# Will this change to a Trainium2 kernel pass its check?

The kernel runs 3 model parts in a row (w2v, aftf, olmo1) on the 8 cores of one Trainium2 chip. It is written with Tile and Bass and kept as a source tree under src/, which a build step joins into one file. The check builds it, runs it in the instruction-level simulator with the race detector on, and compares the outputs with a reference. The source before the change passes.

## The change

~~~diff
--- a/src/aftf/enter.py
+++ b/src/aftf/enter.py
@@ -8,7 +8,7 @@
     with section(K, "enter_aftf") as s:
         ready = norms.mean_var(s, nc, sc)
         s.dve.wait(norms.rstd(s, nc, sc, EPS, a["power"][0:64, 0:1], ready))
-        s.dve.tick(norms.normalize(nc, a["zg2"][:, :], x[:, :], sc))
+        s.pool.wait(s.dve.tick(norms.normalize(nc, a["zg2"][:, :], x[:, :], sc)))
         s.pool.tick(nc.gpsimd.tensor_tensor(out=a["xC"][:, :], in0=x[:, :], in1=a["bo2"][:, :], op=ALU.add))
         s.last(s.dve, x, a["zg2"], a["stg2"])
         s.last(s.pool, x, a["xC"], a["bo2"], a["power"])
--- a/src/aftf/plan.py
+++ b/src/aftf/plan.py
@@ -3,9 +3,9 @@
 PLAN = {
     "pos": (42 * KB, (128, 4, 512), BF16, 6, 9),
     "nearT": (156 * KB + 256, (128, 1280), BF16, 0, 10),
-    "wq2": (22 * KB, (128, 8, 128), BF16, 8, 10),
-    "wk2": (24 * KB, (128, 8, 128), BF16, 8, 10),
-    "wv2": (20 * KB, (128, 8, 128), BF16, 8, 10),
+    "wq2": (22 * KB, (128, 8, 128), BF16, 6, 10),
+    "wk2": (24 * KB, (128, 8, 128), BF16, 6, 10),
+    "wv2": (20 * KB, (128, 8, 128), BF16, 6, 10),
     "wup2": (26 * KB, (128, 8, 512), BF16, 8, 14),
     "wdn2": (34 * KB, (128, 4, 1024), BF16, 8, 14),
     "wo2": (70 * KB, (128, 8, 1024), BF16, 8, 12),
@@ -30,7 +30,7 @@
     "bo2": (199 * KB, (64, 1024), BF16, 5, 8),
     "bd2": (201 * KB, (64, 1024), BF16, 5, 15),
     "vec2": (197 * KB + 160, (128, 40), F32, 0, 15),
-    "rows2": (32 * KB + 256, (1, 4992), BF16, 1, 7),
+    "rows2": (32 * KB + 256, (1, 4992), BF16, 0, 5),
     "stg2": (197 * KB + 512, (128, 3, 16), F32, 4, 15),
     "negmax": (198 * KB + 512, (128, 8), F32, 0, 10),
     "bkrow": (198 * KB + 128, (1, 128), BF16, 0, 10),
--- a/src/olmo1/plan.py
+++ b/src/olmo1/plan.py
@@ -1,7 +1,7 @@
 from src.common.types import BF16, F32
 KB = 1024
 AT = {"gate00": 0, "gate01": 8, "up00": 46, "up01": 54, "gate10": 16, "gate11": 86, "up10": 8, "up11": 54}
-SPAN = {"gate00": (3, 15), "up00": (3, 15), "gate01": (3, 12), "up01": (3, 11), "gate10": (13, 16), "up10": (13, 16), "gate11": (13, 16), "up11": (12, 16)}
+SPAN = {"gate00": (3, 15), "up00": (3, 15), "gate01": (3, 6), "up01": (3, 6), "gate10": (13, 16), "up10": (8, 16), "gate11": (13, 16), "up11": (8, 16)}
 DOWN = {"dn00": (70, 13), "dn01": (78, 13), "dn10": (165, 16), "dn11": (26, 16)}
 PLAN = {
     **{n: (o * KB, (128, 8, 512), BF16, *SPAN[n]) for n, o in AT.items()},
--- a/src/schedule.py
+++ b/src/schedule.py
@@ -29,7 +29,7 @@
     load.entered(K)
     consts.make(K)
     qkv.zeros(K)
-    load_(K, "late_rows", load.late_rows(K))
+    load_(K, "late_rows", load.late_rows(K) + aftf_load.rows(K))
     K.read_rank()
     with exchange.round_of(K, 6, "h0_1", "mixA_d", "mixB_d", "hA_d", "pA_d0", "pA_d1"):
         w2v_enter.rows_first(K)
@@ -38,46 +38,47 @@
         rest = qkv.Rest(K, load.project(K) + load.kept(K) + load.after(K) + load.up(K))
         attend.steps(K, both, 12, rest, head=lambda s: w2v_enter.tiles(K, s))
         scatter(K, "mixA_d", "mixA_s")
-        attend.steps(K, both, 5, rest, kept=attend.FLIPS)
-        project.matmuls(K, A, aftf_load.rows(K) + olmo1_load.gate_up(K, "up00"))
+        attend.steps(K, both, 5, rest, kept=attend.FLIPS, loads=olmo1_load.gate_up(K, "up00", "up01"))
+        project.matmuls(K, A, olmo1_load.gate_up(K, "gate00", "gate01"))
         project.statistics(K, A)
+        aftf_load.columns(K)
         project.norm(K, A)
         project.columns(K, A)
         gather(K, "hA_d", "hA_s")
         project.bias(K, A)
-        attend.steps(K, both, 7, rest)
+        attend.steps(K, both, 7)
         tables.load(K, ACTF.Gelu_apprx_tanh)
-        mlp.run(K, A, range(4), loads=load.down(K) + olmo1_load.vectors(K) + aftf_load.positions(K) + olmo1_load.gate_up(K, "up01"))
-        mlp.run(K, A, downs=range(4))
+        olmo1_load.cast(K)
+        fold = olmo1_fold.Fold(K, 0)
+        olmo1_fold.steps(K, fold)
+        mlp.run(K, A, range(4), loads=load.down(K) + aftf_load.positions(K) + aftf_load.early(K) + aftf_load.after(K))
+        mlp.run(K, A, downs=range(4), dve=False)
         scatter(K, "pA_d0", "pA_s0")
-        mlp.run(K, A, downs=range(4, 8))
+        mlp.run(K, A, downs=range(4, 8), dve=False)
         pA = scatter(K, "pA_d1", "pA_s1", later=True)
         attend.steps(K, both, 4)
-        aftf_load.columns(K)
         pA()
         scatter(K, "mixB_d", "mixB_s")
     with exchange.round_of(K, 5, "x1_d", "hB_d", "mix2_d", "h2_d0", "h2_d1"):
-        finish.run(K, A, ("stg2", 0), aftf_load.early(K) + aftf_load.after(K))
+        finish.run(K, A, ("stg2", 0), olmo1_load.gate_up(K, "up11", "up10"))
         enter.run(K, a["yA"])
         project.columns(K, aftf_groups.ENTER)
         x1 = gather(K, "x1_d", "x1_s", later=True)
         project.matmuls(K, B)
         near.weigh(K)
         project.statistics(K, B)
+        near.flip(K)
         project.norm(K, B)
         project.columns(K, B)
-        near.flip(K)
-        olmo1_load.cast(K)
         x1()
         gather(K, "hB_d", "hB_s")
         project.bias(K, B)
-        warm.run(K, 5)
-        mix.run(K, aftf_load.late(K) + olmo1_load.gate_up(K, "gate00"))
+        mix.run(K, aftf_load.late(K))
         scatter(K, "mix2_d", "mix2_s")
-        fold = olmo1_fold.Fold(K, 0)
+        fold = olmo1_fold.Fold(K, 1)
         olmo1_fold.steps(K, fold, 8)
         mlp.run(K, B, (0, 1))
-        project.matmuls(K, P, aftf_load.mlp(K) + olmo1_load.gate_up(K, "gate01"))
+        project.matmuls(K, P, aftf_load.mlp(K))
         project.statistics(K, P)
         project.norm(K, P)
         mlp.run(K, B, (2,))
@@ -85,11 +86,10 @@
             project.columns(K, p)
             gather(K, p.hd, p.h)
         project.bias(K, P)
-        olmo1_fold.steps(K, fold)
         mlp.run(K, B, (3,), (0, 1), dve=False)
     with exchange.round_of(K, 7, "p2_0_d0", "p2_0_d1", "z3_d", "pB_d0", "pB_d1", "y0_root", "y1_root0"):
         stores.send_stripes(K, a["y0_root"], w2v.A.stripes, a["yA"])
-        mlp.run(K, C, range(4), range(4), loads=olmo1_load.gate_up(K, "up11", "up10", "gate10"))
+        mlp.run(K, C, range(4), range(4), loads=olmo1_load.gate_up(K, "gate10"))
         scatter(K, "p2_0_d0", "p2_0_s0")
         mlp.run(K, C, downs=range(4, 8))
         scatter(K, "p2_0_d1", "p2_0_s1")
@@ -103,7 +103,7 @@
         mlp.run(K, D, range(4))
         down.residual(K)
         tables.load(K, ACTF.Silu)
-        olmo1_fold.steps(K, olmo1_fold.Fold(K, 1))
+        olmo1_fold.steps(K, fold)
         warm.run(K, 3)
         z3()
         scatter(K, "pB_d0", "pB_s0")
--- a/src/w2v/attend.py
+++ b/src/w2v/attend.py
@@ -114,12 +114,14 @@
         step = nc.vector.tensor_scalar(out=dst, in0=src, scalar1=a["vec1"][:, BV : BV + 1], scalar2=None, op0=ALU.add)
     s.last(s.dve, mixed, a["vec1"], a.pair[2])
     return s.dve.tick(step)
-def steps(K, attend, n, rest=None, kept=FLIPS[:1], head=None):
+def steps(K, attend, n, rest=None, kept=FLIPS[:1], head=None, loads=()):
     with section(K, f"attend{attend.i}") as s:
         if head:
             head(s)
         attend.into(s)
-        for _ in range(n):
+        for i in range(n):
             attend.step(rest)
+            if i == 0:
+                K.stream.put(K, s, loads, (s.pe, s.pe.n))
     assert len(attend.copied) == len(attend.flipped) or attend.flipped[-1][1] in kept, "the transposes of a paused unit would be lost"
 
--- a/src/w2v/plan.py
+++ b/src/w2v/plan.py
@@ -3,7 +3,7 @@
 PLAN = {
     **{f"xt{t}": ((46 + 2 * t) * KB, (128, 1024), BF16, 0, 0) for t in range(5)},
     "xe1": (56 * KB, (80, 1024), BF16, 0, 0),
-    "sq": (33 * KB, (128, 4, 1024), BF16, 0, 0),
+    "sq": (147 * KB + 512, (128, 4, 1024), BF16, 0, 0),
     "h0_s": (58 * KB, (128, 8, 80), BF16, 0, 1),
     "h0_0": (0, (128, 8, 640), BF16, 0, 2),
     "h0_1": (10 * KB, (128, 8, 640), BF16, 0, 2),
--- a/src/w2v/qkv.py
+++ b/src/w2v/qkv.py
@@ -38,8 +38,8 @@
 def parity(cols, odd):
     return cols.rearrange("p (i two) -> p i two", two=2)[:, :, odd]
 class Rest:
-    CHUNKS = {2: (1, 1), 3: (1, 1), 4: (1, 1), 5: (2, 1), 6: (1, 1), 7: (1, 0), 12: (3, 0), 13: (0, 1), 14: (0, 1), 15: (0, 1)}
-    WARM = {0: 3, 1: 7, 7: 1, 9: 2, 10: 3, 13: 2, 14: 2, 15: 2, 16: 3, **{i: 3 for i in range(17, 24)}}
+    CHUNKS = {2: (2, 1), 3: (2, 1), 4: (2, 1), 5: (2, 1), 12: (3, 0), 13: (0, 1), 14: (0, 1), 15: (0, 1)}
+    WARM = {0: 3, 1: 7, 6: 2, 7: 2, 9: 2, 10: 3, 13: 2, 14: 2, 15: 2, 16: 5}
     NEEDS = (5, 11, 12)
     def __init__(self, K, loads):
         self.K, self.h0, self.h1, self.marks, self.loads = K, K.A["h0_0"], K.A["h0_1"], [], loads
@@ -53,7 +53,7 @@
         if not place and i in self.NEEDS:
             s.pe.wait(*self.marks)
         if place == 2 and i in self.WARM:
-            bank = 7 if 7 < i < 12 or i > 16 else 5
+            bank = 7 if 5 < i < 12 else 5
             s.pe.wait(*self.free[bank])
             warm.matmuls(K, K.A.bank(bank), self.WARM[i])
             s.last(s.pe, K.A["ident"], K.A.pair[bank // 2])
~~~

## Review

Nothing has been read yet. This call opens src/schedule.py to learn the order of phases around the moved loads, folds and rounds: which sections stand where before the change?

~~~text
$ cat -n src/schedule.py | sed -n '1,80p'
1	from src.aftf import enter, mix, near
2	from src.aftf import groups as aftf_groups
3	from src.aftf import load as aftf_load
4	from src.aftf import plan as aftf_plan
5	from src.common import arena, consts, exchange, finish, mlp, project, stores, tables, warm
6	from src.common.context import Kernel
7	from src.common.types import ACTF
8	from src.olmo1 import down, gateup
9	from src.olmo1 import enter as olmo1_enter
10	from src.olmo1 import fold as olmo1_fold
11	from src.olmo1 import load as olmo1_load
12	from src.olmo1 import plan as olmo1_plan
13	from src.w2v import attend, load, qkv
14	from src.w2v import enter as w2v_enter
15	from src.w2v import config as w2v
16	from src.w2v import plan as w2v_plan
17	from src.w2v.groups import GROUP
18	PLAN = {**consts.PLAN, **w2v_plan.PLAN, **aftf_plan.PLAN, **olmo1_plan.PLAN}
19	def run(tc, ins, outs):
20	    nc = tc.nc
21	    with nc.sbuf_tensor("arena", [128, arena.SIZE // 4], arena.F32) as slab:
22	        K = Kernel(tc, ins, outs, arena.Arena(nc, slab, PLAN))
23	        with tc.manual_schedule():
24	            stages(K)
25	def stages(K):
26	    a, load_ = K.A, K.stream.issue
27	    A, B, (C, D), P = GROUP["A"], GROUP["B"], aftf_groups.STRIPES, aftf_groups.PROJECT
28	    load_(K, "first", load.first(K))
29	    load.entered(K)
30	    consts.make(K)
31	    qkv.zeros(K)
32	    load_(K, "late_rows", load.late_rows(K))
33	    K.read_rank()
34	    with exchange.round_of(K, 6, "h0_1", "mixA_d", "mixB_d", "hA_d", "pA_d0", "pA_d1"):
35	        w2v_enter.rows_first(K)
36	        gather(K, "h0_1", "h0_s")
37	        both = attend.Attend(K, (w2v.A, w2v.B))
38	        rest = qkv.Rest(K, load.project(K) + load.kept(K) + load.after(K) + load.up(K))
39	        attend.steps(K, both, 12, rest, head=lambda s: w2v_enter.tiles(K, s))
40	        scatter(K, "mixA_d", "mixA_s")
41	        attend.steps(K, both, 5, rest, kept=attend.FLIPS)
42	        project.matmuls(K, A, aftf_load.rows(K) + olmo1_load.gate_up(K, "up00"))
43	        project.statistics(K, A)
44	        project.norm(K, A)
45	        project.columns(K, A)
46	        gather(K, "hA_d", "hA_s")
47	        project.bias(K, A)
48	        attend.steps(K, both, 7, rest)
49	        tables.load(K, ACTF.Gelu_apprx_tanh)
50	        mlp.run(K, A, range(4), loads=load.down(K) + olmo1_load.vectors(K) + aftf_load.positions(K) + olmo1_load.gate_up(K, "up01"))
51	        mlp.run(K, A, downs=range(4))
52	        scatter(K, "pA_d0", "pA_s0")
53	        mlp.run(K, A, downs=range(4, 8))
54	        pA = scatter(K, "pA_d1", "pA_s1", later=True)
55	        attend.steps(K, both, 4)
56	        aftf_load.columns(K)
57	        pA()
58	        scatter(K, "mixB_d", "mixB_s")
59	    with exchange.round_of(K, 5, "x1_d", "hB_d", "mix2_d", "h2_d0", "h2_d1"):
60	        finish.run(K, A, ("stg2", 0), aftf_load.early(K) + aftf_load.after(K))
61	        enter.run(K, a["yA"])
62	        project.columns(K, aftf_groups.ENTER)
63	        x1 = gather(K, "x1_d", "x1_s", later=True)
64	        project.matmuls(K, B)
65	        near.weigh(K)
66	        project.statistics(K, B)
67	        project.norm(K, B)
68	        project.columns(K, B)
69	        near.flip(K)
70	        olmo1_load.cast(K)
71	        x1()
72	        gather(K, "hB_d", "hB_s")
73	        project.bias(K, B)
74	        warm.run(K, 5)
75	        mix.run(K, aftf_load.late(K) + olmo1_load.gate_up(K, "gate00"))
76	        scatter(K, "mix2_d", "mix2_s")
77	        fold = olmo1_fold.Fold(K, 0)
78	        olmo1_fold.steps(K, fold, 8)
79	        mlp.run(K, B, (0, 1))
80	        project.matmuls(K, P, aftf_load.mlp(K) + olmo1_load.gate_up(K, "gate01"))
~~~

The schedule lists the order, and line 50 issues olmo1_load.vectors, which the change drops there without adding it elsewhere in the shown lines. Now src/olmo1/load.py: what does vectors load, and what does cast read?

~~~text
$ cat -n src/olmo1/load.py | sed -n '1,70p'
1	def vectors(K):
2	    t = K.A["vec3_b"]
3	    return [(t, t[:, :].rearrange("p (h k) -> p h k", h=2), K.ins["olmo1_g_m"][:].rearrange("(h p k) -> p h k", h=2, k=8))]
4	def cast(K):
5	    K.nc.gpsimd.tensor_copy(K.A["vec3"][:, :], K.A["vec3_b"][:, :])
6	def gate_up(K, *names):
7	    loads = []
8	    for n in names:
9	        c, h, src = int(n[-2]), int(n[-1]), K.ins["olmo1_w_" + n[:-2]]
10	        rows = src[1024 * h : 1024 * h + 1024, 512 * c : 512 * c + 512]
11	        loads.append((K.A[n], K.A[n][:, :, :], rows.rearrange("(p k) n -> p k n", k=8)))
12	    return loads
13	def down(K, *names):
14	    loads = []
15	    for n in names:
16	        c, j = int(n[-2]), int(n[-1])
17	        rows = K.ins["olmo1_w_down"][512 * c : 512 * c + 512, :].rearrange("(p j) n -> p j n", j=4)
18	        for half in (slice(0, 1024), slice(1024, 2048)):
19	            loads.append((K.A[n], K.A[n][:, :, half], rows[:, 2 * j : 2 * j + 2, half]))
20	    return loads
~~~

The schedule shows one use of olmo1_load.vectors at line 50. This call looks over the whole of src for the name vectors: who else issues those loads?

~~~text
$ grep -rnE 'vectors|vec3' src
src/olmo1/plan.py:25:    "vec3": (197 * KB + 320, (128, 16), F32, 0, 15),
src/olmo1/plan.py:26:    "vec3_b": (197 * KB + 384, (128, 16), BF16, 0, 5),
src/olmo1/fold.py:17:        high, g, t = a[f"{w}{self.c}1"], a["vec3"], a[f"ft{self.c}{self.i % 3}"]
src/olmo1/fold.py:23:        low, g, t = a[f"{w}{self.c}0"], a["vec3"], a[f"ft{self.c}{(self.i - 1) % 3}"]
src/olmo1/load.py:1:def vectors(K):
src/olmo1/load.py:2:    t = K.A["vec3_b"]
src/olmo1/load.py:5:    K.nc.gpsimd.tensor_copy(K.A["vec3"][:, :], K.A["vec3_b"][:, :])
src/schedule.py:50:        mlp.run(K, A, range(4), loads=load.down(K) + olmo1_load.vectors(K) + aftf_load.positions(K) + olmo1_load.gate_up(K, "up01"))
src/aftf/load.py:2:from src.common import vectors
src/aftf/load.py:8:    return [vectors.row(K, "rows2", "aftf_" + n, c) for n, c in ROW.items()]
src/aftf/load.py:11:    with section(K, "vectors_aftf") as s:
src/aftf/load.py:13:        s.dve.wait(s.pe.tick(vectors.flip(K, ps, a["rows2"], COLUMNS)))
src/w2v/enter.py:1:from src.common import norms, vectors, warm
src/w2v/enter.py:14:        columns = s.pe.tick(vectors.flip(K, early, a["rows0"], EARLY_COLUMNS))
src/w2v/enter.py:25:        columns = s.pe.tick(vectors.flip(K, late, a["rows1"], LATE_COLUMNS))
src/w2v/load.py:2:from src.common import vectors
src/w2v/load.py:14:    v = {n: vectors.row(K, "rows0", "w2v_" + n, c) for n, c in EARLY.items()}
src/w2v/load.py:23:    return [vectors.row(K, "rows1", "w2v_" + n, c) for n, c in LATE.items()] + [vectors.row(K, "bo1", "w2v_b_o", 0)]
~~~

Line 50 is the single caller of olmo1_load.vectors, and the change removes it, so vec3_b at 197 KB + 384 has a reader in cast and no visible load. Other hazards: reused bytes of sq, rows2, wq2 and the gate tiles; warm bank 7; queue order. The arena is imported from src/common at schedule line 5, and plan entries hold two last numbers whose meaning was not shown. This call opens src/common/arena.py: how does it place tiles and refuse overlaps?

~~~text
$ cat -n src/common/arena.py | sed -n '1,80p'
1	from src.common.types import BF16, F32
2	SIZE = 207 * 1024
3	PAIRS = 4
4	ROOT = {"y0_root": [1280, 1024], "y1_root0": [256, 1024], "y1_root1": [256, 1024], "y2_root0": [256, 1536], "y2_root1": [256, 512]}
5	def width(shape, dtype):
6	    n = 4 if dtype == F32 else 2
7	    for d in shape[1:]:
8	        n *= d
9	    return n
10	def check(plan):
11	    rows = [(o, o + width(s, t), a, b, n) for n, (o, s, t, a, b) in plan.items()]
12	    for i, (lo, hi, a, b, n) in enumerate(rows):
13	        assert hi <= SIZE and lo % 32 == 0, f"{n} ends at {hi}"
14	        for lo2, hi2, a2, b2, n2 in rows[:i]:
15	            assert hi <= lo2 or hi2 <= lo or b < a2 or b2 < a, f"{n} and {n2} share bytes in stages {max(a, a2)}..{min(b, b2)}"
16	class Arena:
17	    def __init__(self, nc, slab, plan):
18	        check(plan)
19	        base = nc.lookup_mloc(slab).addr
20	        self.t = {n: nc.alloc_sbuf_tensor_at(n, list(s), t, offset=base + o) for n, (o, s, t, _, _) in plan.items()}
21	        for name, shape in ROOT.items():
22	            self.t[name] = nc.dram_tensor(name, shape, BF16)
23	        self.pair = [nc.alloc_psum_tensor(f"pair{i}", [128, 2, 512], F32) for i in range(PAIRS)]
24	    def __getitem__(self, name):
25	        return self.t[name]
26	    def bank(self, i):
27	        return self.pair[i // 2][:, i % 2, :]
28	    def half(self, i):
29	        return self.pair[i // 2][:, i % 2, :].bitcast(BF16)
~~~

arena.py lines 10 to 15 assert that tiles alive in a common stage share no bytes. This call reads the first of the plans: what does src/w2v/plan.py hold?

~~~text
$ cat -n src/w2v/plan.py | sed -n '1,57p'
1	from src.common.types import BF16, F32
2	KB = 1024
3	PLAN = {
4	    **{f"xt{t}": ((46 + 2 * t) * KB, (128, 1024), BF16, 0, 0) for t in range(5)},
5	    "xe1": (56 * KB, (80, 1024), BF16, 0, 0),
6	    "sq": (33 * KB, (128, 4, 1024), BF16, 0, 0),
7	    "h0_s": (58 * KB, (128, 8, 80), BF16, 0, 1),
8	    "h0_0": (0, (128, 8, 640), BF16, 0, 2),
9	    "h0_1": (10 * KB, (128, 8, 640), BF16, 0, 2),
10	    "wq1": (121 * KB, (128, 8, 128), BF16, 0, 2),
11	    "wk1": (123 * KB, (128, 8, 128), BF16, 0, 2),
12	    "wv1": (125 * KB, (128, 8, 128), BF16, 0, 2),
13	    "vT": (190 * KB, (128, 640), BF16, 1, 2),
14	    "qA": (135 * KB, (128, 512), BF16, 0, 6),
15	    "qB": (136 * KB, (128, 768), BF16, 0, 6),
16	    "kT0": (137 * KB + 512, (128, 1280), BF16, 0, 5),
17	    "kT1": (159 * KB, (128, 1280), BF16, 0, 5),
18	    "v": (140 * KB, (128, 10, 128), BF16, 0, 6),
19	    "p0": (142 * KB + 512, (128, 640), BF16, 2, 6),
20	    "p1": (142 * KB + 1792, (128, 640), BF16, 2, 6),
21	    "p2": (142 * KB + 3072, (128, 640), BF16, 2, 6),
22	    "p3": (142 * KB + 4352, (128, 640), BF16, 2, 6),
23	    **{f"pT{i}": ((181 * KB, 147 * KB + 512)[i // 2] + 4480 * (i % 2), (128, 5, 448), BF16, 2, 6) for i in range(4)},
24	    "wo1": (70 * KB, (128, 8, 1024), BF16, 0, 7),
25	    "wup1": (86 * KB, (128, 8, 512), BF16, 0, 9),
26	    "wdn1": (94 * KB, (128, 4, 1024), BF16, 0, 11),
27	    "xA": (102 * KB, (64, 1024), F32, 0, 8),
28	    "xB": (106 * KB, (96, 1024), F32, 0, 13),
29	    "xAb": (110 * KB, (64, 1024), BF16, 0, 5),
30	    "xBb": (195 * KB, (96, 1024), BF16, 0, 9),
31	    "mixA_s": (114 * KB, (128, 8, 64), BF16, 2, 4),
32	    "mixA_d": (115 * KB, (128, 8, 64), BF16, 0, 4),
33	    "mixB_s": (116 * KB, (128, 8, 96), BF16, 3, 7),
34	    "mixB_d": (117 * KB + 512, (128, 8, 96), BF16, 0, 7),
35	    "hA_s": (121 * KB, (128, 8, 64), BF16, 4, 6),
36	    "hB_s": (122 * KB, (128, 8, 96), BF16, 7, 9),
37	    "hA_d": (127 * KB, (128, 8, 512), BF16, 0, 6),
38	    "hB_d": (143 * KB, (128, 8, 768), BF16, 7, 9),
39	    "hidA": (159 * KB, (128, 4, 512), BF16, 6, 6),
40	    "hidB": (159 * KB, (128, 4, 768), BF16, 9, 11),
41	    **{f"pA_s{h}": (165 * KB + 4096 * h, (128, 8, 256), BF16, 6, 8) for h in range(2)},
42	    **{f"pA_d{h}": (173 * KB + 4096 * h, (128, 8, 256), BF16, 0, 8) for h in range(2)},
43	    **{f"pB_s{h}": (181 * KB + 6144 * h, (128, 8, 384), BF16, 11, 13) for h in range(2)},
44	    **{f"pB_d{h}": (143 * KB + 6144 * h, (128, 8, 384), BF16, 11, 13) for h in range(2)},
45	    "yA": (193 * KB, (64, 1024), BF16, 8, 10),
46	    "yB": (195 * KB, (96, 1024), BF16, 13, 14),
47	    "rows0": (22 * KB, (1, 2304), BF16, 0, 0),
48	    "rows1": (27 * KB, (1, 2688), BF16, 0, 1),
49	    "vec0": (198 * KB + 576, (128, 18), F32, 0, 2),
50	    "vec1": (197 * KB, (128, 40), F32, 0, 13),
51	    "bo1": (66 * KB, (1, 1024), BF16, 0, 7),
52	    "bd1": (68 * KB, (96, 1024), BF16, 0, 13),
53	    "st1": (62 * KB + 512, (128, 6, 16), F32, 0, 1),
54	    "stg1": (197 * KB + 768, (128, 2, 16), F32, 4, 13),
55	    "att1": (63 * KB, (128, 24, 4), F32, 2, 6),
56	    "zg": (64 * KB, (96, 1024), BF16, 4, 7),
57	}
~~~

The call before reads the w2v plan. This one opens src/aftf/plan.py, where wq2, wk2, wv2 and rows2 change stages: which bytes and stages do its tiles take?

~~~text
$ cat -n src/aftf/plan.py | sed -n '1,37p'
1	from src.common.types import BF16, F32
2	KB = 1024
3	PLAN = {
4	    "pos": (42 * KB, (128, 4, 512), BF16, 6, 9),
5	    "nearT": (156 * KB + 256, (128, 1280), BF16, 0, 10),
6	    "wq2": (22 * KB, (128, 8, 128), BF16, 8, 10),
7	    "wk2": (24 * KB, (128, 8, 128), BF16, 8, 10),
8	    "wv2": (20 * KB, (128, 8, 128), BF16, 8, 10),
9	    "wup2": (26 * KB, (128, 8, 512), BF16, 8, 14),
10	    "wdn2": (34 * KB, (128, 4, 1024), BF16, 8, 14),
11	    "wo2": (70 * KB, (128, 8, 1024), BF16, 8, 12),
12	    "x1_s": (123 * KB + 512, (128, 8, 64), BF16, 8, 10),
13	    "x1_d": (135 * KB, (128, 8, 512), BF16, 7, 10),
14	    "heT": (62 * KB, (128, 512), BF16, 10, 10),
15	    "hvT": (63 * KB, (128, 512), BF16, 10, 10),
16	    "sig": (64 * KB, (128, 512), BF16, 10, 10),
17	    "heN": (65 * KB, (128, 4, 128), BF16, 10, 10),
18	    "hvN": (66 * KB, (128, 4, 128), BF16, 10, 10),
19	    "rden": (114 * KB, (128, 512), F32, 10, 10),
20	    "mix2_s": (119 * KB, (128, 8, 64), BF16, 10, 12),
21	    "mix2_d": (120 * KB, (128, 8, 64), BF16, 10, 12),
22	    "xC": (110 * KB, (64, 1024), F32, 8, 15),
23	    "zg2": (205 * KB, (64, 1024), BF16, 8, 15),
24	    **{f"h2_s{h}": (124 * KB + 512 + 512 * h, (128, 8, 32), BF16, 12, 14) for h in range(2)},
25	    **{f"h2_d{h}": ((127 + 4 * h) * KB, (128, 8, 256), BF16, 10, 14) for h in range(2)},
26	    **{f"hid2_{h}": ((155 + 2 * h) * KB, (128, 4, 256), BF16, 14, 14) for h in range(2)},
27	    **{f"p2_{h}_s{j}": ((165 + 8 * h + 2 * j) * KB, (128, 8, 128), BF16, 14, 15) for h in range(2) for j in range(2)},
28	    **{f"p2_{h}_d{j}": ((169 + 8 * h + 2 * j) * KB, (128, 8, 128), BF16, 10, 15) for h in range(2) for j in range(2)},
29	    "y2": (42 * KB, (64, 1024), BF16, 15, 17),
30	    "bo2": (199 * KB, (64, 1024), BF16, 5, 8),
31	    "bd2": (201 * KB, (64, 1024), BF16, 5, 15),
32	    "vec2": (197 * KB + 160, (128, 40), F32, 0, 15),
33	    "rows2": (32 * KB + 256, (1, 4992), BF16, 1, 7),
34	    "stg2": (197 * KB + 512, (128, 3, 16), F32, 4, 15),
35	    "negmax": (198 * KB + 512, (128, 8), F32, 0, 10),
36	    "bkrow": (198 * KB + 128, (1, 128), BF16, 0, 10),
37	}
~~~

The vec3_b placement at 197 KB + 384 was shown by the grep. This call opens src/olmo1/plan.py in full: which bytes do the fold tiles and the down tiles take, and in what stages?

~~~text
$ cat -n src/olmo1/plan.py | sed -n '1,27p'
1	from src.common.types import BF16, F32
2	KB = 1024
3	AT = {"gate00": 0, "gate01": 8, "up00": 46, "up01": 54, "gate10": 16, "gate11": 86, "up10": 8, "up11": 54}
4	SPAN = {"gate00": (3, 15), "up00": (3, 15), "gate01": (3, 12), "up01": (3, 11), "gate10": (13, 16), "up10": (13, 16), "gate11": (13, 16), "up11": (12, 16)}
5	DOWN = {"dn00": (70, 13), "dn01": (78, 13), "dn10": (165, 16), "dn11": (26, 16)}
6	PLAN = {
7	    **{n: (o * KB, (128, 8, 512), BF16, *SPAN[n]) for n, o in AT.items()},
8	    **{n: (o * KB, (128, 2, 2048), BF16, since, 17) for n, (o, since) in DOWN.items()},
9	    **{f"ft0{i}": ((16 + i) * KB, (128, 512), BF16, 6, 12) for i in range(3)},
10	    **{f"ft1{i}": ((102 + i) * KB, (128, 512), BF16, 9, 16) for i in range(3)},
11	    "z3_s": (67 * KB, (128, 8, 32), BF16, 15, 16),
12	    "z3_d": (135 * KB, (128, 8, 256), BF16, 11, 16),
13	    **{f"hid3_s{q}": ((62 + q) * KB, (128, 2, 256), BF16, 16, 17) for q in range(4)},
14	    "sg0": (193 * KB, (128, 256), F32, 16, 16),
15	    "sg1": (194 * KB, (128, 256), F32, 16, 16),
16	    "y1T": (66 * KB, (128, 256), BF16, 15, 17),
17	    "p3_s0": (102 * KB, (128, 8, 384), BF16, 17, 17),
18	    "p3_s1": (114 * KB, (128, 8, 128), BF16, 17, 17),
19	    "p3_d0": (127 * KB, (128, 8, 384), BF16, 16, 17),
20	    "p3_d1": (133 * KB, (128, 8, 128), BF16, 16, 17),
21	    "y3T0": (67 * KB, (128, 384), BF16, 17, 17),
22	    "y3T1": (66 * KB + 512, (128, 128), BF16, 17, 17),
23	    "y3_0": (121 * KB, (32, 1536), BF16, 17, 17),
24	    "y3_1": (124 * KB, (32, 512), BF16, 17, 17),
25	    "vec3": (197 * KB + 320, (128, 16), F32, 0, 15),
26	    "vec3_b": (197 * KB + 384, (128, 16), BF16, 0, 5),
27	}
~~~

The grep placed readers of vec3 at src/olmo1/fold.py lines 17 and 23. This call opens the file: on which engines does the fold run, and what does it read, write and wait for?

~~~text
$ cat -n src/olmo1/fold.py | sed -n '1,37p'
1	from src.common.section import section
2	from src.common.types import ALU
3	class Fold:
4	    def __init__(self, K, c):
5	        self.K, self.c, self.i, self.scaled, self.added = K, c, 0, [], []
6	        self.todo = [(w, k) for w in ("up", "gate") for k in range(8)]
7	    def into(self, s):
8	        self.s = s
9	    def step(self):
10	        if self.i < len(self.todo):
11	            self.scaled.append(self.scale(*self.todo[self.i]))
12	        if 0 < self.i <= len(self.todo):
13	            self.add(*self.todo[self.i - 1])
14	        self.i += 1
15	    def scale(self, w, k):
16	        s, a, nc = self.s, self.K.A, self.K.nc
17	        high, g, t = a[f"{w}{self.c}1"], a["vec3"], a[f"ft{self.c}{self.i % 3}"]
18	        s.last(s.dve, high, g, t)
19	        s.dve.wait(*self.added[-2:-1])
20	        return s.dve.tick(nc.vector.tensor_scalar(out=t[:, :], in0=high[:, k, :], scalar1=g[:, 8 + k : 9 + k], scalar2=None, op0=ALU.mult))
21	    def add(self, w, k):
22	        s, a, nc = self.s, self.K.A, self.K.nc
23	        low, g, t = a[f"{w}{self.c}0"], a["vec3"], a[f"ft{self.c}{(self.i - 1) % 3}"]
24	        s.dve.wait(self.scaled[self.i - 1])
25	        s.last(s.dve, low, g, t)
26	        w_, gain = low[:, k, :], g[:, k : k + 1]
27	        step = nc.vector.scalar_tensor_tensor(out=w_, in0=w_, scalar=gain, in1=t[:, :], op0=ALU.mult, op1=ALU.add)
28	        self.added.append(s.dve.tick(step))
29	def steps(K, fold, n=None):
30	    left = len(fold.todo) + 1 - fold.i
31	    n = left if n is None else min(n, left)
32	    if not n:
33	        return
34	    with section(K, f"fold{fold.c}{fold.i}") as s:
35	        fold.into(s)
36	        for _ in range(n):
37	            fold.step()
~~~

Spans in the three plans read keep moved tiles apart: sq takes 147.5 to 155.5 KB, rows2 32.25 to 42 KB. The fold reads vec3. Open: the Rest chunks and warm banks. This call reads src/w2v/qkv.py: are chunks complete before NEEDS?

~~~text
$ cat -n src/w2v/qkv.py | sed -n '1,80p'
1	from src.common import warm
2	from src.common.types import ACTF, ALU
3	from src.w2v.config import BLOCK
4	from src.w2v.load import BK, BQ
5	def features(K, ps, w, cols):
6	    for k in range(8):
7	        step = K.nc.tensor.matmul(ps, lhsT=K.A[w][:, k, :], rhs=cols(k), start=k == 0, stop=k == 7)
8	    return step
9	def values(K, ps, cols):
10	    for k in range(8):
11	        step = K.nc.tensor.matmul(ps, lhsT=cols(k), rhs=K.A["wv1"][:, k, :], start=k == 0, stop=k == 7)
12	    return step
13	def zeros(K):
14	    for e in range(2):
15	        K.nc.gpsimd.memset(K.A[f"kT{e}"][64 - 64 * e : 128 - 64 * e, :], 0.0)
16	def keys(K, s, clock, c, n, ps, full):
17	    nc = K.nc
18	    clock.wait(full)
19	    for e in range(2):
20	        kT, rows = K.A[f"kT{e}"], slice(64 * e, 64 * e + 64)
21	        out, bias = kT[rows, c : c + n], K.A["vec0"][rows, BK : BK + 1]
22	        if clock is s.act:
23	            step = nc.scalar.activation(out=out, in_=ps[rows, :], func=ACTF.Identity, bias=bias)
24	        else:
25	            step = nc.vector.tensor_scalar(out=out, in0=ps[rows, :], scalar1=bias, scalar2=None, op0=ALU.add)
26	        s.last(clock, kT, K.A["vec0"])
27	    return clock.tick(step)
28	def queries(K, s, g, c, n, ps, full):
29	    q, b = K.A["q" + g], K.A["vec0"][:, BQ : BQ + 1]
30	    s.dve.wait(full)
31	    s.last(s.dve, q, K.A["vec0"])
32	    return s.dve.tick(K.nc.vector.tensor_scalar(out=q[:, c : c + n], in0=ps, scalar1=b, scalar2=0.125, op0=ALU.add, op1=ALU.mult))
33	def valued(K, s, clock, t, n, ps, full):
34	    clock.wait(full)
35	    s.last(clock, K.A["v"])
36	    copy = K.nc.scalar.copy if clock is s.act else K.nc.vector.tensor_copy
37	    return clock.tick(copy(K.A["v"][:, t : t + n, :], ps.rearrange("p (t f) -> p t f", f=128)))
38	def parity(cols, odd):
39	    return cols.rearrange("p (i two) -> p i two", two=2)[:, :, odd]
40	class Rest:
41	    CHUNKS = {2: (1, 1), 3: (1, 1), 4: (1, 1), 5: (2, 1), 6: (1, 1), 7: (1, 0), 12: (3, 0), 13: (0, 1), 14: (0, 1), 15: (0, 1)}
42	    WARM = {0: 3, 1: 7, 7: 1, 9: 2, 10: 3, 13: 2, 14: 2, 15: 2, 16: 3, **{i: 3 for i in range(17, 24)}}
43	    NEEDS = (5, 11, 12)
44	    def __init__(self, K, loads):
45	        self.K, self.h0, self.h1, self.marks, self.loads = K, K.A["h0_0"], K.A["h0_1"], [], loads
46	        self.free = {5: [], 7: []}
47	        self.pieces = self.all()
48	    def go(self, s, i, place):
49	        K, self.s = self.K, s
50	        n = self.CHUNKS.get(i, (0, 0))[place] if place < 2 else 0
51	        for _ in range(n):
52	            next(self.pieces)
53	        if not place and i in self.NEEDS:
54	            s.pe.wait(*self.marks)
55	        if place == 2 and i in self.WARM:
56	            bank = 7 if 7 < i < 12 or i > 16 else 5
57	            s.pe.wait(*self.free[bank])
58	            warm.matmuls(K, K.A.bank(bank), self.WARM[i])
59	            s.last(s.pe, K.A["ident"], K.A.pair[bank // 2])
60	    def project(self, bank, cols, w, tokens, by, block=1):
61	        ps = self.K.A.bank(bank)[:, cols]
62	        self.s.pe.wait(*self.free[bank])
63	        for k in range(8):
64	            step = self.K.nc.tensor.matmul(ps, lhsT=self.K.A[w][:, k, :], rhs=tokens(k), start=k == 0, stop=k == 7)
65	            if k < 7 and k % by == by - 1:
66	                yield
67	        self.full = self.s.pe.tick(step)
68	        self.s.last(self.s.pe, self.K.A[w], self.K.A[f"h0_{block}"])
69	    def ready(self, bank, mark):
70	        self.free[bank] = [mark]
71	        self.s.last(mark[0], self.K.A.pair[bank // 2])
72	        self.marks.append(mark)
73	    def all(self):
74	        K, h0, h1 = self.K, self.h0, self.h1
75	        first, rest = (lambda k: h1[:, :, 80 * k : 80 * k + 64]), (lambda k: h1[:, :, 80 * k + 64 : 80 * k + 80])
76	        five, seven = K.A.bank(5), K.A.bank(7)
77	        yield from self.project(7, slice(0, 512), "wk1", first, 2)
78	        K.stream.put(K, self.s, self.loads, self.full)
79	        self.ready(7, keys(K, self.s, self.s.act, BLOCK, 512, seven, self.full))
80	        yield
~~~

The cast reads vec3_b, whose load disappears. This call searches the Tile library for unwritten memory: does the scheduler refuse a read of a tensor that nothing has written?

~~~text
$ grep -rnE 'uninit|unwritten|never written|not written|read before|without (a )?writ' lib/concourse
(library or docs, not printed)
~~~

A runtime option check_uninitialized_reads defaults to true in lib/concourse/timeline_sim.py line 176 and bass_interp_rust.pyi lines 453 to 465. This call reads the last part of qkv.py: how many pieces does Rest yield, and in which bank order?

~~~text
$ cat -n src/w2v/qkv.py | sed -n '80,115p'
80	        yield
81	        yield from self.project(5, slice(0, 128), "wk1", rest, 8)
82	        yield
83	        yield from self.project(5, slice(128, 320), "wq1", lambda k: self.some(k, 1), 8)
84	        keys(K, self.s, self.s.dve, BLOCK + 512, 128, five[:, 0:128], self.full)
85	        self.ready(5, queries(K, self.s, "A", 320, 192, five[:, 128:320], self.full))
86	        yield
87	        yield from self.project(7, slice(0, 512), "wv1", first, 2)
88	        self.transposed(7, seven, 0, 512)
89	        yield
90	        yield from self.project(5, slice(0, 128), "wv1", rest, 8)
91	        self.transposed(5, five[:, 0:128], 512, 128)
92	        yield
93	        s, vT, ps = self.s, K.A["vT"], K.A.half(7)[:, 0:640]
94	        s.pe.wait(*self.free[5], *self.free[7])
95	        for t in range(5):
96	            step = K.nc.tensor.transpose(ps[:, 128 * t : 128 * t + 128], vT[:, 128 * t : 128 * t + 128], K.A["ident"][:, :])
97	        s.last(s.pe, vT, K.A["ident"])
98	        s.last(s.act, vT)
99	        self.ready(7, valued(K, s, s.act, 5, 5, ps, s.pe.tick(step)))
100	        yield
101	        yield from self.project(7, slice(0, 320), "wq1", lambda k: parity(h0[:, k, :], 0), 3, block=0)
102	        self.ready(7, queries(K, self.s, "B", 0, 320, seven[:, 0:320], self.full))
103	        yield
104	        yield from self.project(7, slice(0, 192), "wq1", lambda k: self.some(k, 0), 8)
105	        yield
106	        yield from self.project(7, slice(192, 320), "wq1", lambda k: h1[:, 6:8, 80 * k : 80 * k + 64], 8)
107	        yield
108	        yield from self.project(7, slice(320, 448), "wq1", rest, 8)
109	        self.ready(7, queries(K, self.s, "B", 320, 448, seven[:, 0:448], self.full))
110	        yield
111	    def some(self, k, odd):
112	        return self.h1[:, 0:6, 80 * k : 80 * k + 64].rearrange("p r (i two) -> p r i two", two=2)[:, :, :, odd]
113	    def transposed(self, bank, ps, c, n):
114	        self.s.act.wait(self.full)
115	        self.ready(bank, self.s.act.tick(self.K.nc.scalar.copy(self.K.A["vT"][:, c : c + n], ps)))
~~~

The interface line says unwritten bytes raise by default. This call reads lib/concourse/bass_interp_rust.pyi around line 462: does the check hold for SBUF reads by compute engines?

~~~text
$ cat -n lib/concourse/bass_interp_rust.pyi | sed -n '440,475p'
(library or docs, not printed)
~~~

The unwritten source of the cast is the decisive hazard; the other hazards are weighed in the trace. Does the check report that read?

## Verdict

1. The change moves the loads of rows2, up01, gate01, wq2, wk2, wv2, up10 and up11, moves both folds, changes Rest, and drops olmo1_load.vectors from schedule.py line 50.
2. Before, that call filled vec3_b by DMA (olmo1/load.py lines 1 to 3), and the cast (line 5) copied it to vec3. The grep for vectors over src/ shows no other caller, and the change adds none. The cast remains, now ahead of fold 0, so it reads vec3_b with no writer; fold.py lines 17 and 23 use vec3 as gains.
3. Bytes: vec3_b lies at 197 KB + 384; the three plans read place no other tile there. sq now ends at 155.5 KB, below nearT at 156.25 KB; rows2 at 32.25 KB starts where rows1 ends. up10 and up11 begin in stage 8, after gate01 and up01 end in stage 6. The arena assertion finds no clash in these.
4. Rest: qkv.py lines 77 to 100 give 12 pieces before step 12; new CHUNKS take 4 times 3, so bank 7 has no open group at warm steps 6 and 7, which wait on free[7].
5. Queue order and the new sync wait in attend.steps: Tile's lowering was not read, so a deadlock or semaphore race stays open, judged less likely.
6. The Rust stub says unwritten bytes raise by default. The risk that weighs most is the cast: it most likely stops the simulator as a bad read.

Forecast: bad read.

## The check

~~~text
tile_stack_w2v_aftf_olmo1.py: 39 modules, 1454 lines
E   concourse.bass_interp.WorkerFailure: Worker process crashed during simulation: 1 (exit code 1), 2 (exit code 1), 3 (exit code 1), 5 (exit code 1), 6 (exit code 1), 7 (exit code 1)
E   Worker 1 raised RuntimeError: Attempt to read data for sbuf tensor timed_kernel/vec3_b_241 (id: 154) accessed memory that's uninitialized [len(self.mem_ids) = 154]
E   caused by RuntimeError: in instruction I-1394: OpDebugInfo(OpDebugInfoData { op_name: None, tensorizer_id: None, filename: Some("tile_stack_w2v_aftf_olmo1.py"), lineno: Some(814), bass_funcname: Some("olmo1_load__cast"), kernel_name: Some("test_tile_stack_w2v_aftf_olmo1:timed_kernel"), 
E   (The other workers' errors are in this exception's `raised`, and on stderr.)
1 failed
~~~

## Finding the cause

The check stopped as forecast: the read of vec3_b in olmo1_load.cast found uninitialized memory. The patch puts the load back ahead of the cast, in the project section after the moved up loads. Does the kernel then pass, or does another fault appear behind this one?

The message names the SBUF tensor vec3_b, read uninitialized in olmo1_load.cast (src/olmo1/load.py line 5). Lines 1 to 3 of that file build its DMA in vectors, and the one caller in src/ was schedule.py line 50, in the load list of the first mlp.run of group A. The change rewrote that list with load.down, positions, early and after, and left olmo1_load.vectors out. The change also moved the cast ahead of this mlp.run, so putting the load back in the old list would place it after its reader. The load must be issued before the cast; the list of project.matmuls for group A stands before it, and vec3_b has its bytes to itself there.

~~~diff
--- a/src/schedule.py
+++ b/src/schedule.py
@@ -39,7 +39,7 @@
         attend.steps(K, both, 12, rest, head=lambda s: w2v_enter.tiles(K, s))
         scatter(K, "mixA_d", "mixA_s")
         attend.steps(K, both, 5, rest, kept=attend.FLIPS, loads=olmo1_load.gate_up(K, "up00", "up01"))
-        project.matmuls(K, A, olmo1_load.gate_up(K, "gate00", "gate01"))
+        project.matmuls(K, A, olmo1_load.vectors(K) + olmo1_load.gate_up(K, "gate00", "gate01"))
         project.statistics(K, A)
         aftf_load.columns(K)
         project.norm(K, A)
~~~

The cast likely waits for the DMA of vec3_b, vec3 then holds the gains, and both folds read written memory. The check likely passes, with the moved loads and folds kept as the change set them; a later fault of the sync queue or of the warm matmuls remains possible but less likely.

~~~text
tile_stack_w2v_aftf_olmo1.py: 39 modules, 1454 lines
Relative error of output 0 in the simulator: 3.680e-03
Relative error of output 1 in the simulator: 4.888e-03
Relative error of output 2 in the simulator: 5.939e-03
1 passed
~~~

## Why

The change rewrote the load list of the first mlp.run of group A in src/schedule.py and left olmo1_load.vectors out. No other call in src/ built the DMA into vec3_b, while olmo1_load.cast still copied vec3_b into vec3, which holds the gains of both folds. The check stopped in olmo1_load__cast, reporting that the read of vec3_b met uninitialized memory. The next run differed only in olmo1_load.vectors standing in the list of project.matmuls for group A, ahead of the cast, and it passed with the rest of the change in place. In these runs the kernel failed when cast had no load of vec3_b, and it held when that load was listed in a section ahead of cast, as it also is in the source before the change.

Read before the verdict: src/schedule.py:1-80, src/olmo1/load.py:1-70, src/common/arena.py:1-80, src/w2v/plan.py:1-57, src/aftf/plan.py:1-37, src/olmo1/plan.py:1-27, src/olmo1/fold.py:1-37, src/w2v/qkv.py:1-80, src/w2v/qkv.py:80-115, lib/concourse/bass_interp_rust.pyi:440-475.
